# Will this change to a Trainium2 kernel pass its check?

The kernel runs 3 model parts in a row (pythia, phi, minicpm) on the 8 cores of one Trainium2 chip. It is written with Tile and Bass and kept as a source tree under src/, which a build step joins into one file. The check builds it, runs it in the instruction-level simulator with the race detector on, and compares the outputs with a reference. The source before the change passes.

## The change

~~~diff
--- a/src/main.py
+++ b/src/main.py
@@ -18,7 +18,7 @@
     "minicpm.cache phi.down",
     "phi.second minicpm.prepare phi.second",
     "phi.third minicpm.turn phi.third minicpm.ask phi.third minicpm.ask phi.third",
-    "minicpm.keys phi.third minicpm.keys phi.third minicpm.keys phi.third phi.out0 phi.third minicpm.keys",
+    "minicpm.keys phi.third minicpm.keys phi.third minicpm.keys phi.out0 minicpm.keys",
     "minicpm.score",
     "minicpm.context",
     "minicpm.mix phi.last minicpm.mix phi.last minicpm.mix",
--- a/src/minicpm/loads.py
+++ b/src/minicpm/loads.py
@@ -20,10 +20,10 @@
 def rope_keys(k, pair):
     source = k.ins["rot_past"][2 * pair : 2 * pair + 2].rearrange("b (p t) r -> (b p) (t r)", t=32)
     return load(k.rot[pair], (k.rot[pair][:].rearrange("p t r -> p (t r)"), source))
-def gate_up(k, n):
+def gate_up(k, n, row_bytes=None):
     flat = lambda tile, j: tile[:, j].rearrange("p t n -> p (t n)")
     pieces = lambda t, a, b: [(flat(t, j), long_rows(k, name, FL, a, b)) for j, name in enumerate(("w_gate", "w_up"))]
-    return GATE_UP.loads(k.wg, pieces, [n], ROW_BYTES)
+    return GATE_UP.loads(k.wg, pieces, [n], row_bytes)
 def w_down(k, n):
     pieces = lambda t, a, b: [(t[:].rearrange("p t n -> p (t n)"), long_rows(k, "w_down", D, a, b, slice(0, KT_F * P)))]
     return DOWN.loads(k.wd, pieces, [n], ROW_BYTES)
@@ -37,12 +37,12 @@
     return [latents(k, i)]
 def output_weights(k):
     flat = lambda ap: ap.rearrange("p k h e -> p k (h e)")
-    w_uv = load(k.wuv, (flat(k.wuv[:]), flat(k.ins["w_uv"].rearrange("(p k) h e -> p k h e", p=P))), row=ROW_BYTES)
+    w_uv = load(k.wuv, (flat(k.wuv[:]), flat(k.ins["w_uv"].rearrange("(p k) h e -> p k h e", p=P))))
     rows = k.ins["w_o"].rearrange("(j q c) n -> q j (c n)", j=4, c=5)
     w_o = load(k.wo, (k.wo[:].rearrange("p j c n -> p j (c n)"), rows))
     return [w_uv, w_o]
 def late(k):
-    return [*gate_up(k, 1), *gate_up(k, 2), *gate_up(k, 3)]
+    return [*gate_up(k, 1), *gate_up(k, 2), *gate_up(k, 3, ROW_BYTES)]
 def last(k):
     rest = load(k.wdr, (k.wdr[:], k.ins["w_down"][KT_F * P :, :]), row=ROW_BYTES)
     tiles = k.ins["w_down"][0 : KT_F * P, :].rearrange("(p t) n -> p t n", p=P)
--- a/src/phi/down.py
+++ b/src/phi/down.py
@@ -119,11 +119,12 @@
     transpose_p(k, 1, 1, "a")
     yield
     mix_values(k, 1)
+    open_down(k, 1, second)
+    each(0, 6, second)
     transpose_mix(k, 1, "a")
-    yield
+    each(6, JT, second)
     close_chunks(k, first)
-    yield
-    whole_chunks(k, second)
+    close_chunks(k, second)
 def close_chunks(k, chunks):
     mixed(k, 1, chunks)
     for c in chunks:
--- a/src/phi/plan.py
+++ b/src/phi/plan.py
@@ -75,7 +75,7 @@
     "heads": (6, 3),
     "scores": ((7, 3), (6, 7)),
     "probs": ((6, 7), (6, 7)),
-    "mix": (3, 6),
+    "mix": (3, 7),
     "turned_mix": (6, 7),
     "down": ((0, 1, 2, 4, 5), (4, 5, 6, 5, 1)),
     "ahead": 2,
~~~

## Review

The diff reorders the tail of src/phi/down.py, moves the second "mix" entry in src/phi/plan.py from 6 to 7 and drops two phi.third steps in src/main.py. Which generator is phi.third, and which PSUM banks and steps stand around the changed lines of src/phi/down.py?

~~~text
$ cat -n src/phi/down.py | sed -n '1,80p'
1	from src.common.base import CORES, P
2	from src.common.constants import selection
3	from src.common.exchange import all_to_all, hand_on
4	from src.common.reduce import add_residual, tree_sum
5	from src.phi.attention import (
6	    exponentiate, mix_values, row_max, scores, transpose_mix, transpose_p, transpose_qk,
7	)
8	from src.phi.config import AHEAD, CHUNKS, CUT, CW, FLOWS, HALF, JT, NL, PAIRED, TT
9	from src.phi.qkv import finish_qk, finish_v, project_qk, project_v
10	from src.phi.up import finish_up
11	def columns(first, later, j, c):
12	    at = c * CW
13	    return first[j][:, at : at + CW] if at < CUT else later[j][:, at - CUT : at - CUT + CW]
14	def open_down(k, tt, chunks, banks=None):
15	    for c in chunks:
16	        k.down_acc[tt, c] = banks[k.bank_number("down", [tt, c])] if banks else k.bank("down", [P, CW], at=[tt, c])
17	def hidden(k, tt, c, j0, j1):
18	    for j in range(j0, j1):
19	        features = k.hid[:, j, tt * P : (tt + 1) * P]
20	        k.mm(k.down_acc[tt, c][:], features, columns(k.wda, k.wdb, j, c), start=j == 0, stop=False)
21	def mixed(k, tt, chunks):
22	    tokens = slice(tt * P, (tt + 1) * P)
23	    of = lambda j, c: columns(k.woa, k.wob, j, c)
24	    for c in chunks:
25	        for j in range(2):
26	            k.mm(k.down_acc[tt, c][:], k.mixT[:, j, tokens], of(j, c), stop=False)
27	    for c, half in zip(chunks, HALF):
28	        k.mm(k.down_acc[tt, c][:], k.mixT[half, 2, tokens], of(2, c)[half])
29	def take_out(k, tt, c, letter):
30	    k.copy(letter, k.partial[tt][:, c * CW : (c + 1) * CW], k.down_acc[tt, c][:])
31	def by_core(tile):
32	    return tile[:].rearrange("p (s n) -> p s n", s=CORES)
33	def prepare_residual(k):
34	    for tt in range(TT):
35	        add_residual(k, k.total[:, tt, :], k.xres[:, tt, :], k.bsum[:])
36	    k.pool.memset(k.ahead[:], 0.0)
37	    selection(k, k.ahead[:, AHEAD : 2 * AHEAD], k.ident[:].rearrange("p (b a) -> p a b", a=AHEAD))
38	def send_ahead(k):
39	    rows = k.heir.x.shape[0]
40	    all_to_all(k, k.recv_ahead[:], by_core(k.partial[0])[0:rows], "R (h a) S n -> S (R a) h n", a=AHEAD)
41	def hand_ahead(k):
42	    rows = k.heir.x.shape[0]
43	    acc = k.bank("ahead", [rows, NL])
44	    for h in range(2):
45	        select = k.ahead[:, AHEAD * (1 - h) : AHEAD * (1 - h) + rows]
46	        k.xch.reader(k.mm(acc[:], select, k.recv_ahead[:, h, :], start=h == 0, stop=h == 1))
47	    k.add("v", k.mine[:, 0, :], acc[:], k.total[0:rows, 0, :])
48	    hand_on(k, k.xch.flow(), k.heir.x[:], k.mine[:])
49	    k.copy("p", k.heir.xs[:], k.mine[:, 0, :])
50	def send_partial(k, tt):
51	    all_to_all(k, k.recv[tt][:], by_core(k.partial[tt]), "R p S n -> S p R n")
52	def reduce_partial(k, tt):
53	    tree_sum(k, k.rows_of[tt].mine[:, 0, :], k.recv[tt][:], k.four[tt][:], k.two[tt][:], k.total[:, tt, :])
54	def down(k):
55	    prepare_residual(k)
56	    open_down(k, 0, range(CHUNKS))
57	    each = lambda j, *chunks: [hidden(k, 0, c, j, j + 1) for c in chunks or range(CHUNKS)]
58	    each(0, 0, 1, 2)
59	    transpose_qk(k, 0)
60	    each(0, 3, 4)
61	    each(1, 0, 1)
62	    scores(k, 0)
63	    for pair in range(2):
64	        row_max(k, 0, pair)
65	        exponentiate(k, 0, pair)
66	    k.act.preload_act_table_set("gelu_apprx_tanh_and_others")
67	    finish_up(k, 5, 7)
68	    each(1, 2, 3, 4)
69	    each(2)
70	    each(3)
71	    transpose_p(k, 0, 0, "v")
72	    transpose_p(k, 0, 1, "v")
73	    each(4, 0, 1, 2)
74	    mix_values(k, 0)
75	    finish_up(k, 7, JT)
76	    each(4, 3, 4)
77	    each(5, 0, 1, 2)
78	    transpose_mix(k, 0, "v")
79	    each(5, 3, 4)
80	    each(6)
~~~

Those lines gave open_down, hidden, mixed and take_out with the first part of down, but not the changed tail and not which generator is phi.third. What does the rest of src/phi/down.py, around the diff's hunk at line 119, do with first, second, each and the copies out, and where do its yields fall?

~~~text
$ cat -n src/phi/down.py | sed -n '81,160p'
81	    each(7)
82	    for chunks in PAIRED:
83	        for c in chunks:
84	            hidden(k, 0, c, 8, JT)
85	        mixed(k, 0, chunks)
86	        for c in chunks:
87	            take_out(k, 0, c, "va"[c % 2])
88	    send_ahead(k)
89	def second(k):
90	    project_qk(k, 1, *range(4))
91	    hand_ahead(k)
92	    send_partial(k, 0)
93	    project_qk(k, 1, 4)
94	    yield
95	    finish_qk(k, 1)
96	    project_v(k, 1, 0, 20)
97	    finish_v(k, 1)
98	    k.xch.settle()
99	    k.xch.close()
100	def third(k):
101	    k.xch.open([k.recv[1][:], *(y[:] for y in k.y), *k.heir.receives()], FLOWS + k.heir.FLOWS)
102	    first, second, *_ = PAIRED
103	    each = lambda j0, j1, chunks: [hidden(k, 1, c, j0, j1) for c in chunks]
104	    yield
105	    open_down(k, 1, first)
106	    each(0, 1, first)
107	    yield
108	    transpose_qk(k, 1)
109	    k.act.preload_act_table_set("exp_and_others")
110	    yield
111	    each(1, 3, first)
112	    scores(k, 1)
113	    for pair in range(2):
114	        row_max(k, 1, pair)
115	        exponentiate(k, 1, pair)
116	    each(3, JT, first)
117	    yield
118	    transpose_p(k, 1, 0, "v")
119	    transpose_p(k, 1, 1, "a")
120	    yield
121	    mix_values(k, 1)
122	    transpose_mix(k, 1, "a")
123	    yield
124	    close_chunks(k, first)
125	    yield
126	    whole_chunks(k, second)
127	def close_chunks(k, chunks):
128	    mixed(k, 1, chunks)
129	    for c in chunks:
130	        take_out(k, 1, c, "va"[c % 2])
131	def whole_chunks(k, chunks, banks=None):
132	    open_down(k, 1, chunks, banks)
133	    for c in chunks:
134	        hidden(k, 1, c, 0, JT)
135	    close_chunks(k, chunks)
136	def last(k):
137	    *_, one, other = PAIRED
138	    whole_chunks(k, one, k.heir.banks)
139	    yield
140	    whole_chunks(k, other, k.heir.banks)
141	    send_partial(k, 1)
~~~

The first 80 lines of src/phi/down.py showed that k.bank places a down accumulator by the "down" entry with index tt and c when open_down gets no banks. What does src/phi/plan.py, from the diff's fourth file, say about the banks of mix, turned_mix, down and the other PSUM names?

~~~text
$ cat -n src/phi/plan.py | sed -n '50,110p'
50	    "p0": held([P, HL, P], "down"),
51	    "p1": held([P, HL, T], "third"),
52	    "pT0": held([P, HL, 1, P], "down"),
53	    "pT1": held([P, HL, 2, P], "third"),
54	    "mix": held([P, TT, MIXED * P], "down third"),
55	    "mixT": held([P, MIXED, T], "down last"),
56	    **{f"partial{tt}": held([P, D], ("down second", "third end")[tt]) for tt in range(TT)},
57	    **{f"recv{tt}": held([P, CORES, NL], f"{('qkv', 'third')[tt]} out{tt}") for tt in range(TT)},
58	    "recv_ahead": held([P, 2, NL], "qkv second"),
59	    "ahead": held([P, 3 * AHEAD], "down second"),
60	    "mine": held([2 * AHEAD, 1, NL], "second"),
61	    "xres": held([P, TT, NL], "begin down"),
62	    "total": held([P, TT, NL], "down out1", F32),
63	    **{f"four{tt}": held([P, 4, NL], f"out{tt}") for tt in range(TT)},
64	    **{f"two{tt}": held([P, 2, NL], f"out{tt}", F32) for tt in range(TT)},
65	    **{f"y{tt}": held([P, D], "third end") for tt in range(TT)},
66	}
67	BANKS = {
68	    "wait": 0,
69	    "gains": 5,
70	    "turned": ((6, 7), (6,), (7,), (6,), (7,)),
71	    "spread": 7,
72	    "up": (0, 1, 2, 3, 4, 5),
73	    "qk": (6, 6),
74	    "v": (3, 3),
75	    "heads": (6, 3),
76	    "scores": ((7, 3), (6, 7)),
77	    "probs": ((6, 7), (6, 7)),
78	    "mix": (3, 6),
79	    "turned_mix": (6, 7),
80	    "down": ((0, 1, 2, 4, 5), (4, 5, 6, 5, 1)),
81	    "ahead": 2,
82	}
~~~

Lines 100-126 show eight segments in phi third, six after the change, and plan.py puts down tt 1 chunks in banks 4, 5, 6, 5, 1 while old mix tt 1 took bank 6. From the diff's hunk in src/main.py: what is the whole step order, which steps interleave, and how are generators and banks driven?

~~~text
$ cat -n src/main.py | sed -n '1,80p'
1	from src.common.program import run, shards_of
2	from src.minicpm.layer import MiniCPM
3	from src.phi.layer import Phi
4	from src.pythia.layer import Pythia
5	LAYERS = (Pythia, Phi, MiniCPM)
6	TIMELINE = (
7	    "pythia.head",
8	    "pythia.two",
9	    "pythia.up",
10	    "pythia.rest phi.fetch",
11	    "phi.hand pythia.down0 phi.early0 pythia.down0 phi.early0 pythia.down0 pythia.down0",
12	    "pythia.down1 phi.early1 pythia.down1 phi.early1 pythia.down1 phi.early1 pythia.down1",
13	    "pythia.down2 phi.early2 pythia.down2 pythia.down2 pythia.down2",
14	    "pythia.down3 phi.early3 pythia.down3 pythia.down3 phi.early3" + " pythia.down3" * 5,
15	    "phi.begin pythia.stores phi.lift pythia.last",
16	    "phi.up pythia.last_stores pythia.end",
17	    "phi.qkv minicpm.hand minicpm.fetch",
18	    "minicpm.cache phi.down",
19	    "phi.second minicpm.prepare phi.second",
20	    "phi.third minicpm.turn phi.third minicpm.ask phi.third minicpm.ask phi.third",
21	    "minicpm.keys phi.third minicpm.keys phi.third minicpm.keys phi.third phi.out0 phi.third minicpm.keys",
22	    "minicpm.score",
23	    "minicpm.context",
24	    "minicpm.mix phi.last minicpm.mix phi.last minicpm.mix",
25	    "minicpm.ffn phi.stores minicpm.ffn phi.out1 minicpm.ffn phi.stores minicpm.ffn phi.end",
26	)
27	def input_shard_spec():
28	    return shards_of(LAYERS)
29	def tile_stack_pythia_phi_minicpm_kernel(tc, ins, outs):
30	    run(tc, LAYERS, TIMELINE, ins, outs)
~~~

Lines 67-82 of src/phi/plan.py gave bank 7 for scores and probs tt 0 or 1 entries and for turned_mix. In src/phi/attention.py, which src/phi/down.py imports, in what order and with which engine are scores, probs, mix and turned_mix written and read at tt 1?

~~~text
$ cat -n src/phi/attention.py | sed -n '1,80p'
1	from src.common.base import BF16, P
2	from src.common.constants import causal_block
3	from src.common.pe import accumulate, turn, turn_heads_out
4	from src.common.softmax import divided_by, exponentials, mask_block, negated_row_max
5	from src.phi.config import E, HL, MIXED, NL, REST, SCALE
6	PAIRS = [slice(h, h + 2) for h in range(0, HL, 2)]
7	def transpose_qk(k, tt):
8	    turned = k.bank("heads", [E, 2 * HL, P], BF16, tt)
9	    turn_heads_out(k, "v", k.qkT[:, :, tt * P : (tt + 1) * P], turned[:], k.qk[:, tt])
10	def scores(k, tt):
11	    n = (tt + 1) * P
12	    k.scores_of[tt] = [k.bank("scores", [P, 2, n], at=[tt, pair]) for pair in range(2)]
13	    for h in range(HL):
14	        pair = (k.qkT[:, h, tt * P : (tt + 1) * P], k.qkT[:, HL + h, 0:n])
15	        accumulate(k, k.scores_of[tt][h // 2][:, h % 2, :], [pair])
16	def row_max(k, tt, pair):
17	    s, n = k.scores_of[tt][pair], (tt + 1) * P
18	    mask_block(k, s[:, :, tt * P : n], causal_block(k))
19	    negated_row_max(k, k.neg[:, tt, PAIRS[pair]], s[:], SCALE)
20	def exponentiate(k, tt, pair):
21	    for i in range(2):
22	        h = PAIRS[pair].start + i
23	        neg, total = k.neg[:, tt, h : h + 1], k.sums[:, tt, h : h + 1]
24	        exponentials(k, k.p[tt][:, h, :], k.scores_of[tt][pair][:, i, :], neg, SCALE, sums=total)
25	def transpose_p(k, tt, pair, letter):
26	    heads, n = PAIRS[pair], tt + 1
27	    turned = k.bank("probs", [P, 2, n, P], BF16, [tt, pair])
28	    blocks = [(i, rb) for i in range(2) for rb in range(n)]
29	    turn(k, [(turned[:, i, rb, :], k.p[tt][:, heads.start + i, rb * P : (rb + 1) * P]) for i, rb in blocks])
30	    k.copy(letter, k.pT[tt][:, heads, :, :], turned[:])
31	def mix_values(k, tt):
32	    m = k.bank("mix", [P, HL, E], at=tt)
33	    for h in range(HL):
34	        v = [k.v[:, rb, h * E : (h + 1) * E] for rb in range(tt + 1)]
35	        accumulate(k, m[:, h, :], [(k.pT[tt][:, h, rb, :], v[rb]) for rb in range(tt + 1)])
36	    out = k.mix[:, tt, 0:NL].rearrange("p (h e) -> p h e", h=HL)
37	    divided_by(k, out, m[:], k.sums[:, tt, :].unsqueeze(2), k.inverse[:, tt, :].unsqueeze(2))
38	    k.copy("v", k.mix[:, tt, NL : NL + REST], k.mix[:, tt, NL - REST : NL])
39	def transpose_mix(k, tt, letter):
40	    turned = k.bank("turned_mix", [P, MIXED, P], BF16, tt)
41	    turn(k, [(turned[:, j, :], k.mix[:, tt, j * P : (j + 1) * P]) for j in range(MIXED)])
42	    k.copy(letter, k.mixT[:, :, tt * P : (tt + 1) * P], turned[:])
~~~

The diff changes the row argument of gate_up and w_uv in src/minicpm/loads.py, whose meaning no line has shown. Where in src/ are ROW_BYTES, PAIRED, MIXED, bank_number, the row and row_bytes arguments and the load and loads functions defined and used?

~~~text
$ grep -rnE 'ROW_BYTES|row_bytes|row=|def loads?\(|def bank|bank_number|PAIRED|GATE_UP|HALF =|def steps|def long_rows' src
src/pythia/passes.py:16:def steps_of(k, t0, t1, tiles=(0, 1)):
src/common/arena.py:61:    def bank_number(self, owner, purpose, at):
src/common/arena.py:66:    def bank(self, owner, purpose, at, shape, dtype):
src/common/arena.py:67:        n = self.bank_number(owner, purpose, at)
src/common/arena.py:98:    def bank(self, purpose, shape, dtype=F32, at=None):
src/common/arena.py:100:    def bank_number(self, purpose, at=None):
src/common/arena.py:101:        return self._arena.bank_number(self._owner, purpose, at)
src/common/stream.py:10:def load(tiles, *pieces, row=None):
src/common/stream.py:51:    def loads(self, tiles, pieces, which=None, row=None):
src/common/stream.py:53:        return [load(tiles[n], *pieces(tiles[n], *self.cuts[n]), row=row) for n in which]
src/phi/down.py:8:from src.phi.config import AHEAD, CHUNKS, CUT, CW, FLOWS, HALF, JT, NL, PAIRED, TT
src/phi/down.py:16:        k.down_acc[tt, c] = banks[k.bank_number("down", [tt, c])] if banks else k.bank("down", [P, CW], at=[tt, c])
src/phi/down.py:82:    for chunks in PAIRED:
src/phi/down.py:102:    first, second, *_ = PAIRED
src/phi/down.py:137:    *_, one, other = PAIRED
src/phi/config.py:17:PAIRED = ((0, 1), (2,), (3,), (4,))
src/phi/config.py:21:HALF = (slice(0, REST), slice(REST, P))
src/build.py:158:def load(name):
src/minicpm/config.py:24:GATE_UP = Chunks.every(5, KD)
src/minicpm/config.py:34:ROW_BYTES = 2048
src/minicpm/layer.py:32:        return self.banks[self.bank_number(purpose, at)][:]
src/minicpm/layer.py:34:        return self.banks16[self.bank_number(purpose, at)]
src/minicpm/plan.py:4:    B, BL, C, DOWN, FL, GATE_UP, H, HE, HL, HQ, KT_F, KV, NB, NL, Q, QW, REM, ROT, ROW, ROW_END, ST, WINDOW,
src/minicpm/plan.py:14:    **GATE_UP.tiles("wg", lambda n: [P, 2, n, FL], lambda load: "context ffn" if load else "score ffn"),
src/minicpm/ffn.py:6:from src.minicpm.config import B, DOWN, EPS, GATE_UP, KT_F, NB, NL, OUT_ENGINES, REM
src/minicpm/ffn.py:36:            k.mm(out, k.h2t[:, t, :], GATE_UP.of(k.wg, t, 2)[:, :, a : a + w], start=t == 0)
src/minicpm/cache.py:36:        banks = [k.banks[k.bank_number("staging", [i, half, g])] for g in range(2)]
src/minicpm/loads.py:3:from src.minicpm.config import C, DOWN, FL, GATE_UP, KT_F, Q, QW, ROW_BYTES, ROW_COS, ROW_GC, ROW_SIN
src/minicpm/loads.py:13:def long_rows(k, name, width, a, b, rows=slice(None)):
src/minicpm/loads.py:19:    return load(k.lat[i], (k.lat[i][:].rearrange("p t c -> p (t c)"), source), row=ROW_BYTES)
src/minicpm/loads.py:26:    return GATE_UP.loads(k.wg, pieces, [n], ROW_BYTES)
src/minicpm/loads.py:29:    return DOWN.loads(k.wd, pieces, [n], ROW_BYTES)
src/minicpm/loads.py:40:    w_uv = load(k.wuv, (flat(k.wuv[:]), flat(k.ins["w_uv"].rearrange("(p k) h e -> p k h e", p=P))), row=ROW_BYTES)
src/minicpm/loads.py:47:    rest = load(k.wdr, (k.wdr[:], k.ins["w_down"][KT_F * P :, :]), row=ROW_BYTES)
~~~

PAIRED is ((0, 1), (2,), (3,), (4,)), so second is chunk 2 in bank 6, and after the change mix and turned_mix at tt 1 follow in bank 7; ROW_BYTES is 2048. From the grep hits in src/common/arena.py: does a new bank tile wait on the older one, and can phi and minicpm claim the same bank?

~~~text
$ cat -n src/common/arena.py | sed -n '28,107p'
28	            begin.setdefault(stage, n)
29	            steps[stage] = n
30	    staged = {stage.split(".")[0] for stage in steps}
31	    out = {}
32	    for owner, (tiles, _) in plans.items():
33	        for name, tile in tiles.items():
34	            ends = (0, len(timeline))
35	            if owner in staged:
36	                ends = begin[f"{owner}.{tile.first}"], steps[f"{owner}.{tile.last}"]
37	            assert ends[0] <= ends[1], f"{owner}.{name} ends before it begins"
38	            out[owner, name] = (tile.bytes, *ends)
39	    return out
40	class Arena:
41	    def __init__(self, ctx, tc, plans, timeline):
42	        self.plans, self.timeline, self.step, self.keys = plans, timeline, 0, {}
43	        self.lives = lives(plans, timeline)
44	        self.at = pack(self.lives, SBUF_BYTES)
45	        self.sbuf = ctx.enter_context(tc.sbuf_pool(name="arena", bufs=1))
46	        self.psum = ctx.enter_context(tc.psum_pool(name="banks", bufs=1))
47	    def check(self, owner, name):
48	        _, first, last = self.lives[owner, name]
49	        assert first <= self.step <= last, f"{owner}.{name} is used in '{self.timeline[self.step]}', outside its life"
50	    def check_view(self, view):
51	        self.check(*self.keys[view.tensor.name])
52	    def tile(self, owner, name):
53	        held, label = self.plans[owner][0][name], f"{owner}_{name}"
54	        at = self.at[owner, name]
55	        tile = self.sbuf.tile(list(held.shape), held.dtype, name=label, tag=label, bufs=held.bufs, offset=at)
56	        self.keys[tile[:].tensor.name] = owner, name
57	        return tile
58	    def finish(self):
59	        unused = set(self.lives) - set(self.keys.values())
60	        assert not unused, f"tiles that nothing names: {sorted(unused)}"
61	    def bank_number(self, owner, purpose, at):
62	        n = self.plans[owner][1][purpose]
63	        for key in at if isinstance(at, list) else [] if at is None else [at]:
64	            n = n[key]
65	        return n
66	    def bank(self, owner, purpose, at, shape, dtype):
67	        n = self.bank_number(owner, purpose, at)
68	        return self.psum.tile(shape, dtype, name=f"{owner}_{purpose}_b{n}", offset=n * BANK_BYTES)
69	class Series:
70	    def __init__(self, scope, name, n):
71	        self.scope, self.name, self.n = scope, name, n
72	    def __len__(self):
73	        return self.n
74	    def __getitem__(self, i):
75	        if not 0 <= i < self.n:
76	            raise IndexError(f"{self.name}{i}")
77	        return getattr(self.scope, f"{self.name}{i}")
78	class Scope:
79	    def __init__(self, arena, owner, outer=None):
80	        self._arena, self._owner, self._outer, self._placed = arena, owner, outer, {}
81	    def __getattr__(self, name):
82	        if name.startswith("_"):
83	            raise AttributeError(name)
84	        tiles = self._arena.plans[self._owner][0]
85	        if name in tiles:
86	            self._arena.check(self._owner, name)
87	            if name not in self._placed:
88	                self._placed[name] = self._arena.tile(self._owner, name)
89	            return self._placed[name]
90	        if f"{name}0" in tiles:
91	            return Series(self, name, sum(1 for _ in takewhile(lambda i: f"{name}{i}" in tiles, count())))
92	        if self._outer is None:
93	            raise AttributeError(f"{self._owner} has no {name}")
94	        return getattr(self._outer, name)
95	    def new(self, name):
96	        self._arena.check(self._owner, name)
97	        return self._arena.tile(self._owner, name)
98	    def bank(self, purpose, shape, dtype=F32, at=None):
99	        return self._arena.bank(self._owner, purpose, at, shape, dtype)
100	    def bank_number(self, purpose, at=None):
101	        return self._arena.bank_number(self._owner, purpose, at)
102	    def scratch(self, purpose, cols, at=None):
103	        return self.bank(purpose, [P, cols], at=at)[:]
~~~

The grep pointed to src/minicpm/layer.py lines 32 and 34, where bank tiles come from self.banks and self.banks16 by bank_number, and main.py line 21 runs minicpm.keys between phi.third steps. How are those banks made, and which segments do the minicpm steps have?

~~~text
$ cat -n src/minicpm/layer.py | sed -n '1,80p'
1	from src.common.base import BANK, BF16, P
2	from src.common.layer import Layer
3	from src.minicpm import config, plan
4	from src.minicpm.attention import context_stage, score
5	from src.minicpm.constants import pad_w_q
6	from src.minicpm.ffn import ffn
7	from src.minicpm.front import ask, keys, prepare, turn_x
8	from src.minicpm.loads import cache as cache_loads, query_weights, vectors, w_q
9	from src.minicpm.mix import mix
10	def hand(k):
11	    pad_w_q(k, 0)
12	    k.stream.run("minicpm_queries", query_weights(k))
13	def fetch(k):
14	    pad_w_q(k, 1)
15	    k.stream.run("minicpm_vectors", [*vectors(k), *w_q(k, 1)])
16	def cache(k):
17	    k.stream.run("minicpm_cache0", cache_loads(k, 0))
18	class MiniCPM(Layer):
19	    NAME = "minicpm"
20	    TILES, BANKS, SHARDS, WARM = plan.TILES, plan.BANKS, config.SHARDS, config.WARM
21	    FLOWS = config.FLOWS
22	    STAGES = {
23	        "hand": hand, "fetch": fetch, "cache": cache, "prepare": prepare, "turn": turn_x, "ask": ask, "keys": keys,
24	        "score": score, "context": context_stage, "mix": mix, "ffn": ffn,
25	    }
26	    def start(self):
27	        self.banks = [self.bank("whole", [P, BANK], at=n) for n in range(8)]
28	        self.banks16 = [b[:].bitcast(BF16) for b in self.banks]
29	    def receives(self):
30	        return [t[:] for t in (self.qrecv, self.kvrecv, self.mrecv, self.x2t, self.precv, self.orow)]
31	    def whole(self, purpose, at=None):
32	        return self.banks[self.bank_number(purpose, at)][:]
33	    def whole16(self, purpose, at=None):
34	        return self.banks16[self.bank_number(purpose, at)]
35	    def wait(self, name, moving=None):
36	        return self.idle(self.whole("wait", name), name, moving)
~~~

The grep pointed to src/minicpm/plan.py line 14, where the wg tiles hold context or score up to ffn. Which spans hold wg, wuv and wo, which the diff's loads fill, and which bank numbers do the minicpm names used in turn, ask and keys have?

~~~text
$ cat -n src/minicpm/plan.py | sed -n '8,87p'
8	    "wkv": held([P, KD, KV], "hand ask"),
9	    "wuk": held([P, 2, HL * HE], "hand prepare"),
10	    **{f"lat{i}": held([P, ST, C], ("cache", "turn", "turn", "keys")[i] + " context") for i in range(BL)},
11	    **{f"rot{n}": held([P, 32, ROT], "turn keys") for n in range(2)},
12	    "wuv": held([P, 2, H, HE], "score mix"),
13	    "wo": held([P, 4, 5, NL], "score mix"),
14	    **GATE_UP.tiles("wg", lambda n: [P, 2, n, FL], lambda load: "context ffn" if load else "score ffn"),
15	    **DOWN.tiles("wd", lambda n: [P, n, D], "mix ffn"),
16	    **{f"wdl{n}": held([P, D // 2], "mix ffn") for n in range(2)},
17	    "wdr": held([REM, D], "mix ffn"),
18	    "rows": held([1, ROW_END], "fetch prepare"),
19	    "gat": held([P, KD], "fetch turn"),
20	    "gmt": held([P, KD], "fetch ffn"),
21	    "s4": held([P, B], "prepare ffn"),
22	    "ranks": held([B, CORES], "prepare keys", F32),
23	    "sel4": held([B, BL], "prepare"),
24	    "sel": held([B, BL, 64], "prepare keys"),
25	    "idp": held([P, 2, H], "prepare context"),
26	    "gcb": held([P, C], "prepare score"),
27	    "cm": held([B, KV], "prepare keys", F32),
28	    "sm": held([B, ROT], "prepare keys", F32),
29	    "rope": held([P, ROT], "prepare ask"),
30	    "cs": held([P, 2], "prepare", F32),
31	    "nsin": held([P, 1], "prepare", F32),
32	    "m7": held([B, 2], "prepare", F32),
33	    "x": held([B, D], "hand turn"),
34	    "xs": held([B, NL], "hand mix"),
35	    "xt": held([P, KD, B], "turn ask"),
36	    "sqjunk": held([B, D], "turn"),
37	    "ssum": held([B, 1], "turn", F32),
38	    "ra": held([B, 1], "turn ask", F32),
39	    "rab": held([B, HQ], "turn ask", F32),
40	    "rat": held([HQ, B], "ask", F32),
41	    "wukt": held([HE, HL, 2, P], "prepare ask"),
42	    "qt": held([HQ, HL * B], "ask"),
43	    "qsend": held([B, HL * ROW], "ask ffn"),
44	    "kvsend": held([B, KV], "ask ffn"),
45	    "qrecv": held([B, HL * ROW], "turn score"),
46	    "kvrecv": held([B, KV], "turn keys"),
47	    "nrow": held([B, KV], "keys", F32),
48	    "nturn": held([B, ROT], "keys", F32),
49	    "dexp": held([B, CORES, KV], "keys"),
50	    "junk": held([P, C], "keys"),
51	    "ssq": held([P, 2], "keys", F32),
52	    "rst": held([P, 2], "keys score", F32),
53	    "nlat": held([P, 2, C + ROT], "keys context"),
54	    "ncol": held([P, 2, 6], "score"),
55	    "snew": held([P, 2], "score context", F32),
56	    "qe": held([P, 2, BL, 64], "prepare score"),
57	    "qr": held([P, BL, 64], "prepare score"),
58	    **{f"kt{i}": held([P, ST, P, 2], "keys score" if i < 2 else "score") for i in range(BL)},
59	    "rott": held([P, BL * 4, P], "keys score"),
60	    "pm": held([P, 8, P, 2], "score context"),
61	    **{f"ptw{i}": held([P, 2, 8, H, 2], "context") for i in range(2)},
62	    **{f"mx{i}": held([P, 4], "score context", F32) for i in range(2)},
63	    **{f"m4{i}": held([P, 1], "score context", F32) for i in range(2)},
64	    **{f"nb{i}": held([P, 1], "score context", F32) for i in range(2)},
65	    **{f"sums{i}": held([P, 5], "score context", F32) for i in range(2)},
66	    **{f"total{i}": held([P, 1], "context", F32) for i in range(2)},
67	    **{f"rs{i}": held([P, 1], "context", F32) for i in range(2)},
68	    **{f"rsb{i}": held([P, 2, H], "context", F32) for i in range(2)},
69	    **{f"dg{i}": held([P, 2, H], "context") for i in range(2)},
70	    "ctxt": held([P, 2, BL, H], "context mix"),
71	    "mixrow": held([P, 640], "mix ffn"),
72	    "mrecv": held([P, 640], "turn mix"),
73	    "mixt": held([P, 5, 4, B], "mix"),
74	    "part": held([P, NL], "mix ffn"),
75	    "x2s": held([B, KD, B], "mix ffn"),
76	    "x2t": held([P, KD, B], "turn ffn"),
77	    "h2t": held([P, KD, B], "ffn"),
78	    "sq2": held([P, KD, B], "ffn"),
79	    "sqs": held([P, B], "ffn"),
80	    "r2": held([P, 1], "ffn", F32),
81	    "gz": held([P, 224], "mix ffn", F32),
82	    "hid": held([P, 224], "ffn"),
83	    "hidt": held([P, KT_F, B], "ffn"),
84	    "hidr": held([REM, B], "ffn"),
85	    "psend": held([P, CORES, NB], "ffn"),
86	    "precv": held([P, CORES, NB], "turn ffn"),
87	    "fin": held([P, NB], "ffn"),
~~~

Phi's k.bank takes a fresh PSUM tile at n times BANK_BYTES, while minicpm start makes eight whole banks that it keeps; wg1 onward lives from context. The bank numbers lay beyond line 87. What do the following lines of src/minicpm/plan.py give for the staging, turn, ask and keys banks?

~~~text
$ cat -n src/minicpm/plan.py | sed -n '88,130p'
88	    "orow": held([B, D], "turn ffn"),
89	}
90	BANKS = {
91	    "whole": (0, 1, 2, 3, 4, 5, 6, 7),
92	    "wait": {
93	        "queries": 2, "rope scores": 2, "third keys": 6, "third rest": 4, "fourth keys": 6, "reciprocals": 3, "context": 2,
94	        "mix": 2, "x2": 0, "activation": 2,
95	        "hid": 2, "shares": 0,
96	    },
97	    "x": (0, 1),
98	    "rows": 0,
99	    "rms": 0,
100	    "w_uk": (1, 2),
101	    "new": 1,
102	    "queries": 2,
103	    "absorbed": (0, 1),
104	    "rope": 3,
105	    "keys": (0, 5),
106	    "staging": (((2, 3), (0, 1)), ((2, 3), (0, 1)), ((4, 5), (6, 7)), ((4, 5), (6, 7))),
107	    "position": (6, 7),
108	    "columns": 7,
109	    "received": (4, 0, 1),
110	    "scores": ((0, 1, 2, 3), (4, 5, 6, 7)),
111	    "weights": {(0, 0): (0, 1), (0, 2): (2, 3), (1, 0): (1, 3), (1, 2): (4, 5), (1, 3): (1, 3)},
112	    "context": (0, 2),
113	    "reciprocals": (2, 6),
114	    "heads": (0, 1, 2),
115	    "mix": (7, 0, 1, 3, 4),
116	    "w_o": (2, 6),
117	    "x2": (3, 4),
118	    "gate_up": 5,
119	    "squares": 7,
120	    "hid": (0, 1, 3, 4),
121	    "down": (2, 7, 0),
122	    "out": 6,
123	}
~~~

BANKS gives staging (2, 3), (0, 1) and later (4, 5), (6, 7), and keys (0, 5), while "third keys" waits use 6. From the import of ask, keys, prepare and turn_x in src/minicpm/layer.py: in which segment do keys, received, position and the waits touch banks, and where is start relative to phi.third?

~~~text
$ cat -n src/minicpm/front.py | sed -n '40,118p'
40	            out = k.whole("queries")[:, B * h : B * h + B]
41	            k.mm(out, k.wq[n][:, col : col + P], k.xt[:, t, :], start=t == 0 and h == 0)
42	def queries_to_sbuf(k):
43	    heads = lambda ap: ap.rearrange("p (h b) -> p h b", b=B)
44	    q = k.whole("queries")[0:HQ, 0 : HL * B]
45	    k.mul("v", heads(k.qt[:]), heads(q), k.rat[:].unsqueeze(1).to_broadcast([HQ, HL, B]))
46	def absorb_w_uk(k):
47	    dst = k.qsend[:, 0 : HL * ROW].rearrange("b (h c) -> b h c", c=ROW)
48	    where = [(0, 0), (0, 1), (0, 2), (1, 0), (1, 1)]
49	    outs = [k.whole("absorbed", bank)[GROUPS[g], 0:C] for bank, g in where]
50	    rope = k.whole("rope")[0:B, 0 : HL * ROT].rearrange("b (h r) -> b h r", r=ROT)
51	    for h in range(HL):
52	        k.mm(outs[h], k.qt[0:HE, B * h : B * h + B], k.wukt[:, h].rearrange("e n c -> e (n c)"), start=True)
53	    for h in range(HL):
54	        k.mm(rope[:, h, :], k.qt[64:96, B * h : B * h + B], k.rope[64:96, :], start=h == 0)
55	    for h, (bank, _) in enumerate(where):
56	        k.copy("va"[bank], dst[:, h, 0:C], outs[h])
57	    k.copy("a", dst[:, :, C:ROW], rope)
58	def _to_sequences(k, there, here):
59	    all_to_all(k, there[:], here[:], "R (S i) f -> S (R i) f", i=BL)
60	def send_new_latent(k):
61	    _to_sequences(k, k.kvrecv, k.kvsend)
62	def send_queries(k):
63	    _to_sequences(k, k.qrecv, k.qsend)
64	def prepare(k):
65	    fills(k)
66	    rope_constants(k)
67	    transpose_w_uk(k)
68	    new_latent_constants(k)
69	    late_constants(k)
70	def turn_x(k):
71	    x_is_here = transpose_x(k)
72	    k.stream.run("minicpm_cache", [*rope_keys_of_all(k), *cache(k, 1), *cache(k, 2)], x_is_here)
73	    rms_of_x(k)
74	def ask(k):
75	    project_queries(k, range(KD))
76	    rms_to_columns(k)
77	    project_new_latent(k)
78	    send_new_latent(k)
79	    queries_to_sbuf(k)
80	    yield
81	    absorb_w_uk(k)
82	    send_queries(k)
83	def keys(k):
84	    k.stream.run("minicpm_more_cache", cache(k, 3))
85	    rot_transposes(k, 0)
86	    rot_evacuations(k, 0, "va")
87	    yield
88	    early_latents(k, 0)
89	    new_latent_rows(k)
90	    yield
91	    early_latents(k, 1)
92	    yield
93	    new_latent(k)
94	    rot_transposes(k, 1)
~~~

Keys runs rot_transposes 0, early_latents 0 and new_latent_rows, early_latents 1, then new_latent and rot_transposes 1; start's place relative to phi.third was not shown. The open question from the diff is the dropped row=ROW_BYTES, which the grep traced to src/common/stream.py lines 10 and 51: what do row and its default change in queues, semaphores or descriptors?

~~~text
$ cat -n src/common/stream.py | sed -n '1,75p'
1	from typing import NamedTuple
2	from src.common.arena import held
3	from src.common.order import hold
4	RING, RINGS = 8, 3
5	LANDED = 16
6	class Load(NamedTuple):
7	    tiles: list
8	    pieces: tuple
9	    row: int | None
10	def load(tiles, *pieces, row=None):
11	    return Load(tiles if isinstance(tiles, list) else [tiles], pieces, row)
12	def one_each(tiles, source):
13	    return [load(tile, (tile[:], source(n))) for n, tile in enumerate(tiles)]
14	class Stream:
15	    def __init__(self, tc):
16	        self.tc, self.queue = tc, tc.nc.sync
17	        self.rings = [[tc.alloc_semaphore(f"ring{r}_{i}") for i in range(RING)] for r in range(RINGS)]
18	    def run(self, name, loads, after=None):
19	        done, issued = {}, []
20	        sems, landed = self.rings.pop(0), [0] * RING
21	        self.rings.append(sems)
22	        with self.tc.tile_critical(name=name, done=done):
23	            if after is not None:
24	                hold(self.tc, self.tc.active_crit_inst, after, "stream gate")
25	            for n, (tiles, pieces, row) in enumerate(loads):
26	                slot = n % RING
27	                if len(issued) >= RING:
28	                    self.queue.wait_ge(*issued[-RING])
29	                for there, source in pieces:
30	                    sent = self.queue.dma_start(out=there, in_=source, max_dma_last_dim=row)
31	                    sent.then_inc(sems[slot], LANDED)
32	                    landed[slot] += LANDED
33	                issued.append((sems[slot], landed[slot]))
34	                done[issued[-1]] = tiles
35	class Chunks:
36	    def __init__(self, *cuts):
37	        self.cuts = cuts
38	    @classmethod
39	    def every(cls, n, total):
40	        return cls(*((t, t + n) for t in range(0, total, n)))
41	    def __len__(self):
42	        return len(self.cuts)
43	    def find(self, t):
44	        return next((n, t - a) for n, (a, b) in enumerate(self.cuts) if a <= t < b)
45	    def of(self, tiles, t, dim=1):
46	        n, at = self.find(t)
47	        return tiles[n][(slice(None),) * dim + (at,)]
48	    def tiles(self, name, shape, life, **kw):
49	        lives = life if callable(life) else lambda n: life
50	        return {f"{name}{n}": held(shape(b - a), lives(n), **kw) for n, (a, b) in enumerate(self.cuts)}
51	    def loads(self, tiles, pieces, which=None, row=None):
52	        which = range(len(self.cuts)) if which is None else which
53	        return [load(tiles[n], *pieces(tiles[n], *self.cuts[n]), row=row) for n in which]
54	def apart(queue, *pieces):
55	    for there, source in pieces:
56	        queue.dma_start(out=there, in_=source)
57	def row(vector):
58	    return vector.unsqueeze(0)
59	def rows_by_partition(source, n):
60	    return source.rearrange("(p t) f -> p t f", t=n)
~~~

Lines 18-34 of src/common/stream.py show that row reaches dma_start as max_dma_last_dim, while ring, increment of 16 and waits are built without it. Its default inside dma_start was not read, nor were the place of start and the lines of early_latents. Does the changed kernel pass the build, race detector and comparison?

## Verdict

1. The change merges the end of phi.third. Chunk 2 opens in bank 6 right after mix_values, hidden products surround transpose_mix, mix at tt 1 moves to bank 7, and w_uv, wg0, wg1 and wg2 lose the row limit.
2. Before, probs pair 0, mix and chunk 2 followed one another in bank 6; probs pair 1 and turned_mix in bank 7. Now bank 7 carries probs pair 1, mix, turned_mix. transpose_p copies probs out before mix_values; divided_by reads mix before turned_mix, whose input it produces. Source order gives no cycle.
3. Bank 6 carries probs pair 0, then chunk 2. Chunks 0 and 1 stay in banks 4 and 5. Three accumulations are open in three banks; j=0 starts chunk 2, and mixed(first) and mixed(second) both follow transpose_mix and close them.
4. MiniCPM's whole banks: the fourth phi.third of main.py line 20 precedes keys, and the merged segment lies between early_latents 0 and early_latents 1. Staging for i 0 and 1 lists banks 2, 3, 0, 1. new_latent and rot_transposes 1 come later. Chunk 2 leaves bank 6 earlier than before. The place where start is called and the code of early_latents were not read, so this stays partly open.
5. Dropped rows change only max_dma_last_dim; w_o already loads without it, and counts stay 16 per piece. The library default was not read, also open.
6. The bank handover of step 4 weighs most; it likely holds.

Forecast: passes.

## The check

~~~text
tile_stack_pythia_phi_minicpm.py: 47 modules, 2845 lines
Relative error of output 0 in the simulator: 3.905e-03
Relative error of output 1 in the simulator: 5.795e-03
Relative error of output 2 in the simulator: 7.276e-03
1 passed
~~~

## What the pass rests on

The kernel passed, so the question of the last notes is answered with yes. Chunk 2 stays open in bank 6 across transpose_mix, whose bank is 7, so the bank choice of turned_mix seems decisive. Which lines of lib/concourse/tile.py deal with releasing a tile, with offset placements and with a deadlock on a tile slot?

~~~text
$ grep -rnE 'deadlock|[Rr]elease|overlap|offset=|slot' lib/concourse/tile.py
(library or docs, not printed)
~~~

The forty shown lines name seeding of pool slots at lines 89-95 of lib/concourse/tile.py and then collective slots, but not when a tile is released or what overlapping offsets do. Do the pages in docs/ say when a pool tile gives up its memory and what happens on a later use?

~~~text
$ grep -rnE 'offset=|last use|last access|releas(e|ed) (of|the|a) (tile|slot)|tile slot|released' docs
(library or docs, not printed)
~~~

The previous lines left open when a placed tile is released. How does lib/concourse describe a pool tile whose offset overlaps another tile, its release after the latest access, and the tile slot wait in the scheduler?

~~~text
$ grep -rnE 'waiting for tile slot|last access|overlapping (tile|offset|slot)|(tile|slot)s? (that )?overlap|released? (after|when|once|at)' lib/concourse
(library or docs, not printed)
~~~

Grep in lib/concourse gave nothing on slot release, while docs/trainium-docs/programming-models/02-tile.md lines 48-61 came up in docs/ as the text on tile offsets. What do these lines say about two tiles that overlap and are used alternately, and about the waits Tile adds?

~~~text
$ cat -n docs/trainium-docs/programming-models/02-tile.md | sed -n '44,68p'
(library or docs, not printed)
~~~

Lines 48-64 of 02-tile.md say that a first write waits for the last use of tiles written earlier on its bytes, and that some overlaps end the compile as a deadlock. Chunk 2 starts in bank 6 before transpose_mix and ends after it. What does the check say when turned_mix at tt 1 shares bank 6?

The entry 7 for turned_mix at tt 1 in src/phi/plan.py keeps transpose_mix out of bank 6, where chunk 2 is written from j=0 before it and last used in close_chunks after it. With 6, the first write of turned_mix waits for the copy out of down_acc[1, 2]. That copy follows the closing products in mixed, which read mixT, which the copy from turned_mix writes. The waits form a cycle, so Tile's scheduler should refuse the kernel with a deadlock on a tile slot.

~~~diff
--- a/src/phi/plan.py
+++ b/src/phi/plan.py
@@ -76,7 +76,7 @@
     "scores": ((7, 3), (6, 7)),
     "probs": ((6, 7), (6, 7)),
     "mix": (3, 7),
-    "turned_mix": (6, 7),
+    "turned_mix": (6, 6),
     "down": ((0, 1, 2, 4, 5), (4, 5, 6, 5, 1)),
     "ahead": 2,
 }
~~~

Deadlock at the build: Tile's scheduler reports a deadlock on tile slots that involves the turned_mix tile in bank 6 and the down tile in bank 6; no core of the simulator runs.

~~~text
tile_stack_pythia_phi_minicpm.py: 47 modules, 2845 lines
E   concourse.bass_interp.DeadlockException: Deadlock detected!
E   Tile phi_turned_mix_b6_8731 (needed by I-8732, InstMatmult from src/common/layer.py:25) is waiting for a slot of tag 'offset=12288 bytes=2048 bufs=1 align_bytes=32' of pool 'banks' (bufs=1); all of that tag's slots are held by phi_down_b6_8724.
E   If the tiles on a line above must be live at the same time, raise bufs= for their tag or give some of them another tag.
E   If tiles on the same bytes must be live at the same time, give one of them other bytes, for example with offset= or a larger ring window.
Core 0 deadlocked waiting for tile slot phi_turned_mix_b6_8731 (space=PSUM, bytes=262144, tag=Some("offset=12288 bytes=2048 bufs=1 align_bytes=32_banks_98")) in I-8732
(cores stuck: [0]; every core's waits and its program are in check.log)
1 failed
~~~

## Why

In src/phi/down.py the changed third opens the down tile of chunk 2 in bank 6 before transpose_mix and closes it afterwards. The closing products in mixed read mixT, which is copied from turned_mix, and src/phi/plan.py puts turned_mix at tt 1 in bank 7. The changed kernel passed. With that entry set to 6, Tile's scheduler stopped at the build: phi_turned_mix_b6_8731 waited for the slot held by phi_down_b6_8724. The runs do not isolate the move of mix to bank 7, the dropped row limits or the interleaving with minicpm.keys. In these versions, the down accumulators left open across transpose_mix lay in other banks than turned_mix wherever the kernel passed, and the version that put turned_mix into the bank of one of them, whose close needed mixT, ended in a deadlock.

Read before the verdict: src/phi/down.py:1-80, src/phi/down.py:81-160, src/phi/plan.py:50-110, src/main.py:1-80, src/phi/attention.py:1-80, src/common/arena.py:28-107, src/minicpm/layer.py:1-80, src/minicpm/plan.py:8-87, src/minicpm/plan.py:88-130, src/minicpm/front.py:40-118, src/common/stream.py:1-75.
